# Will this change to a Trainium2 kernel pass its check?

The kernel runs 3 model parts in a row (unet, mamba780, pythia1b) on the 8 cores of one Trainium2 chip. It is written with Tile and Bass and kept as a source tree under src/, which a build step joins into one file. The check builds it, runs it in the instruction-level simulator with the race detector on, and compares the outputs with a reference. The source before the change passes.

## The change

~~~diff
--- a/src/common/consts.py
+++ b/src/common/consts.py
@@ -12,10 +12,10 @@
     ("nsel", "const", 3168, (96, 6), BF),
     ("pswap", "const", 3200, (128, 128), F32),
     ("dtap", "const", 5184, (128, 5, 4, 128), BF),
-    ("ga", "act", 33408, (128, 128), F32),
-    ("gb", "act", 33920, (128, 128), F32),
-    ("rsel", "act", 34432, (10, 3), BF),
-    ("gind", "act", 37504, (4, 128), F32),
+    ("rsel", "const", 1184, (10, 3), BF),
+    ("ga", "late", 10752, (128, 128), F32),
+    ("gb", "late", 11264, (128, 128), F32),
+    ("gind", "late", 11776, (4, 128), F32),
 ]
 NEG = -(2.0**100)
 def diagonal(nc, t, width, fill, shift=0):
@@ -65,5 +65,8 @@
     by_half = s.headsel[:].rearrange("h a (b e) -> h a b e", b=2)
     g.affine_select(out=by_half, in_=by_half, compare_op=OP.not_equal, fill=1.0, base=0, pattern=[[-2, 3], [-1, 2], [0, 64]], channel_multiplier=1)
     g.memset(s.dtrow[:], 0.0)
+    for t in (s.k0, s.k1, s.ks):
+        g.memset(t[64:65, :], 1.0)
+    g.memset(s.vaug[:, :, :, 64:65], 1.0)
     g.memset(s.vrow_p[:], 0.0)
 
--- a/src/common/exchange.py
+++ b/src/common/exchange.py
@@ -1,23 +1,25 @@
 from contextlib import contextmanager
 from src.common.types import GROUP
+LOCAL = 2
 @contextmanager
 def opened(k, outs, pieces):
-    with k.tc.collective(replica_groups=GROUP, shared_outs=outs, sems=pieces + 1) as cc:
+    with k.tc.collective(replica_groups=GROUP, shared_outs=outs, sems=pieces + LOCAL) as cc:
         yield cc
-def gather(k, cc, moves):
-    incs = [cc.remote_dma_broadcast_einops(out, in_, remote_sem=cc.sems[n], repeat=pattern, sizes=sizes, local_sem=cc.sems[-1])
-            for n, (out, in_, pattern, sizes) in enumerate(moves)]
-    finish(k, cc, moves, incs)
-def scatter(k, cc, moves):
-    incs = [cc.remote_dma_broadcast_einops(out, in_, remote_sem=cc.sems[n], rearrange=pattern, sizes=sizes, local_sem=cc.sems[-1])
-            for n, (out, in_, pattern, sizes) in enumerate(moves)]
-    finish(k, cc, moves, incs)
-def finish(k, cc, moves, incs):
+def exchange(k, cc, moves, form):
+    left, incs = k.nc.gpsimd.remote_dma_broadcast_local_sem_inc, []
+    for n, (out, in_, pattern, sizes) in enumerate(moves):
+        mine = cc.sems[n % LOCAL - LOCAL]
+        if n >= LOCAL:
+            cc.wait_inc(mine, left, acquire_for_writing=[moves[n - LOCAL][1]], block_collective=True)
+        incs.append(cc.remote_dma_broadcast_einops(out, in_, remote_sem=cc.sems[n], sizes=sizes, local_sem=mine, **{form: pattern}))
+    for n in range(max(0, len(moves) - LOCAL), len(moves)):
+        cc.wait_inc(cc.sems[n % LOCAL - LOCAL], left, acquire_for_writing=[moves[n][1]], block_collective=True)
     for n, inc in enumerate(incs):
         cc.wait_inc(cc.sems[n], inc, acquire=[moves[n][0]])
-    sources = list({id(m[1].tensor): m[1] for m in moves}.values())
-    cc.wait_inc(cc.sems[-1], k.nc.gpsimd.remote_dma_broadcast_local_sem_inc * len(moves), acquire_for_writing=[m[1] for m in moves] if len(sources) < len(moves) else sources,
-                block_collective=True)
+def gather(k, cc, moves):
+    exchange(k, cc, moves, "repeat")
+def scatter(k, cc, moves):
+    exchange(k, cc, moves, "rearrange")
 def channels(pieces, a, b, cols):
     rows = [a[32 * r : 32 * r + 32, 0:cols] for r in range(4)] + [b[:, 0:cols]]
     return [(pieces[r][:, :, 0:cols], rows[r], "R (p c) f -> S (R p) c f", dict(c=2, p=16)) for r in range(5)]
--- a/src/unet/attention.py
+++ b/src/unet/attention.py
@@ -3,20 +3,17 @@
 from src.common.vectors import head
 from src.unet.config import V_OWN
 from src.unet.intake import pieces
-MAX, NORM, COPY = {"s": 0, 0: 2, 1: 8}, {"s": 6, 0: 12, 1: 15}, {0: 14, 1: 17}
-ROW, EXP = {"s": 1, 0: 7, 1: 13}, {"s": (4, 5, 6, 7), 0: (9, 10, 12, 13), 1: (15, 16, 17, 18)}
-S1, TURN, S2 = {"s": (1, 2), 0: (5, 6, 10, 13), 1: (16, 17, 23, 24)}, {"s": 4, 0: 14, 1: 26}, {"s": (8, 9, 11, 12), 0: (18, 19, 21, 22), 1: (27, 28, 30, 31)}
-PV, XP = {"s": 15, 0: 25, 1: 32}, {"s": 20, 0: 29, 1: 33}
-PV_BANK, XP_BANK = {"s": 4, 0: 5, 1: 4}, {"s": 7, 0: 6, 1: 7}
 NT = {"s": 2, 0: 4, 1: 4}
 SLOT = {"s": 2, 0: 0, 1: 1}
+S1, TURN = {"s": (1, 2), 0: (4, 5, 10, 12), 1: (13, 15, 21, 23)}, {"s": 3, 0: 14, 1: 26}
+S2, PV, BACK = {"s": (6, 7, 8, 11), 0: (17, 18, 19, 22), 1: (27, 28, 29, 31)}, {"s": 20, 0: 25, 1: 32}, {"s": 24, 0: 30, 1: 33}
+BANK2 = {"s": (2, 3, 7, 2), 0: (3, 7, 2, 3), 1: (7, 2, 3, 7)}
+BANKP = {"s": 4, 0: 5, 1: 4}
+ROW, EXP = {"s": 1, 0: 7, 1: 14}, {"s": (2, 3, 4, 6), 0: (9, 10, 11, 12), 1: (15, 16, 17, 18)}
+MAX, NORM, COPY = {"s": (1, 2), 0: (3, 4, 5, 6), 1: (7, 8, 11, 12)}, {"s": 10, 0: 14, 1: 17}, {0: 15, 1: 18}
 class Heads:
     def __init__(self, s):
-        own = [slice(0, 64), slice(64, 128)]
-        self.q = {"s": s.qs[:], 0: s.qo[own[0]], 1: s.qo[own[1]]}
-        self.k = {"s": s.ks[:], 0: s.ko[own[0]], 1: s.ko[own[1]]}
-        self.row = {"s": s.negrow[0:1, 0, :], 0: s.negrow[0:1, 1, :], 1: s.negrow[64:65, 0, :]}
-        self.one = {"s": s.ones[0:1, :], 0: s.ones[0:1, :], 1: s.ones[64:65, :]}
+        self.q, self.k = {"s": s.qs, 0: s.q0, 1: s.q1}, {"s": s.ks, 0: s.k0, 1: s.k1}
         self.pt = {"s": s.pt0, 0: s.pt1, 1: s.pt0}
         self.tok = {"s": s.mixtoks, 0: s.mixtok0, 1: s.mixtok1}
         self.mix = {"s": s.mixs, 0: s.mix0, 1: s.mix1}
@@ -25,82 +22,76 @@
     x = pieces(k, "a")
     def first(h, tt, free):
         t.wait_ge(k.dve, free)
-        t.matmul(k.bank(tt % 2), lhsT=hd.q[h][:, 128 * tt : 128 * tt + 128], rhs=hd.k[h], start=True, stop=True).then_inc(k.pe, 1)
-    def values(pair):
-        for tt in (2 * pair, 2 * pair + 1):
-            for c in range(10):
-                m = t.matmul(k.bank(4 + pair, 128, 192, 192 * (tt % 2)), lhsT=x[c % 5][:, c // 5, 128 * tt : 128 * tt + 128], rhs=s.wqkv[:, c, V_OWN : V_OWN + 192],
-                             start=c == 0, stop=c == 9)
-        m.then_inc(k.pe, 1)
+        t.matmul(k.bank(tt % 2), lhsT=hd.q[h][0:64, 128 * tt : 128 * tt + 128], rhs=hd.k[h][0:64], start=True, stop=True).then_inc(k.pe, 1)
+    def values(tt):
+        for c in range(10):
+            m = t.matmul(k.bank(4 + tt // 2, 128, 192, 192 * (tt % 2)), lhsT=x[c % 5][:, c // 5, 128 * tt : 128 * tt + 128], rhs=s.wqkv[:, c, V_OWN : V_OWN + 192],
+                         start=c == 0, stop=c == 9)
+        if tt % 2:
+            m.then_inc(k.pe, 1)
     def turn(h):
-        t.wait_ge(k.dve, MAX[h] + NT[h])
+        t.wait_ge(k.dve, MAX[h][-1])
         for tt in range(NT[h]):
             m = t.matmul(k.bank(6, 1, 128, 128 * tt), lhsT=s.negm[:, 4 * SLOT[h] + tt : 4 * SLOT[h] + tt + 1], rhs=s.ident[:], start=True, stop=True)
         m.then_inc(k.pe, 1)
     def second(h, rt, free):
-        n = 128 * NT[h]
         t.wait_ge(k.act, free)
-        t.matmul(k.bank(2 + rt % 2, 128, n), lhsT=hd.k[h][:, 128 * rt : 128 * rt + 128], rhs=hd.q[h][:, 0:n], start=True, stop=False)
-        t.matmul(k.bank(2 + rt % 2, 128, n), lhsT=hd.one[h], rhs=hd.row[h][:, 0:n], start=False, stop=True).then_inc(k.pe, 1)
+        t.matmul(k.bank(BANK2[h][rt], 128, 128 * NT[h]), lhsT=hd.k[h][:, 128 * rt : 128 * rt + 128], rhs=hd.q[h][:], start=True, stop=True).then_inc(k.pe, 1)
     def mix(h):
         t.wait_ge(k.act, EXP[h][3])
         for tt in range(NT[h]):
             for rt in range(4):
-                m = t.matmul(k.bank(PV_BANK[h], 128, 65, 66 * tt), lhsT=hd.pt[h][:, rt, 128 * tt : 128 * tt + 128], rhs=s.vaug[:, rt, SLOT[h], 0:65], start=rt == 0, stop=rt == 3)
+                m = t.matmul(k.bank(BANKP[h], 128, 65, 66 * tt), lhsT=hd.pt[h][:, rt, 128 * tt : 128 * tt + 128], rhs=s.vaug[:, rt, SLOT[h], 0:65], start=rt == 0, stop=rt == 3)
         m.then_inc(k.pe, 1)
     def back(h):
-        t.wait_ge(k.dve, NORM[h] + 2)
+        t.wait_ge(k.dve, NORM[h])
         for tt in range(NT[h]):
-            m = t.matmul(k.bank(XP_BANK[h], 64, 128, 128 * tt), lhsT=hd.tok[h][:, tt, :], rhs=s.ident[:], start=True, stop=True)
+            m = t.matmul(k.bank(BANKP[h], 64, 128, 128 * tt), lhsT=hd.tok[h][:, tt, :], rhs=s.ident[:], start=True, stop=True)
         m.then_inc(k.pe, 1)
-    first("s", 0, 0), first("s", 1, 0), values(0), turn("s")
-    first(0, 0, 1), first(0, 1, 2), values(1)
-    second("s", 0, ROW["s"] + 1), second("s", 1, ROW["s"] + 1), first(0, 2, 3), second("s", 2, 4), second("s", 3, 5), first(0, 3, 4)
-    turn(0), mix("s"), first(1, 0, 5), first(1, 1, 6)
-    second(0, 0, ROW[0] + 1), second(0, 1, ROW[0] + 1), back("s"), second(0, 2, 9), second(0, 3, 10), first(1, 2, 9), first(1, 3, 10)
-    mix(0), turn(1)
-    second(1, 0, ROW[1] + 1), second(1, 1, ROW[1] + 1), back(0), second(1, 2, 15), second(1, 3, 16)
-    mix(1), back(1)
+    first("s", 0, 0), first("s", 1, 0), values(0), turn("s"), first(0, 0, 1), first(0, 1, 2)
+    second("s", 0, 1), second("s", 1, 1), second("s", 2, 1), values(1), first(0, 2, 3), second("s", 3, 2), first(0, 3, 4)
+    values(2), first(1, 0, 5), turn(0), first(1, 1, 6), values(3)
+    second(0, 0, 7), second(0, 1, 7), second(0, 2, 7), mix("s"), first(1, 2, 7), second(0, 3, 9), first(1, 3, 8), back("s")
+    mix(0), turn(1), second(1, 0, 14), second(1, 1, 14), second(1, 2, 14), back(0), second(1, 3, 15), mix(1), back(1)
 def scalar_engine(k, hd):
     s, a = k.s, k.nc.scalar
-    def values(pair, pe):
+    def values(half, pe):
         a.wait_ge(k.pe, pe)
-        a.copy(s.vaug[:, 2 * pair : 2 * pair + 2, :, 0:64], k.bank(4 + pair, 128, 384).rearrange("p (t h e) -> p t h e", t=2, h=3)).then_inc(k.act, 1)
+        a.copy(s.vaug[:, 2 * half : 2 * half + 2, :, 0:64], k.bank(4 + half, 128, 384).rearrange("p (t h e) -> p t h e", t=2, h=3)).then_inc(k.act, 1)
     def row(h):
         a.wait_ge(k.pe, TURN[h])
-        a.copy(hd.row[h][:, 0 : 128 * NT[h]], k.bank(6, 1, 128 * NT[h])).then_inc(k.act, 1)
-    def exps(h, rts):
+        a.copy(hd.q[h][64:65, :], k.bank(6, 1, 128 * NT[h])).then_inc(k.act, 1)
+    def exps(h, *rts):
         for rt in rts:
             a.wait_ge(k.pe, S2[h][rt])
-            a.activation(hd.pt[h][:, rt, 0 : 128 * NT[h]], k.bank(2 + rt % 2, 128, 128 * NT[h]), FN.Exp, scale=0.125).then_inc(k.act, 1)
-    values(0, 3), row("s"), values(1, 7), exps("s", range(4)), row(0), exps(0, (0, 1))
-    a.wait_ge(k.pe, XP["s"])
-    a.activation(s.mixs[:], k.bank(7, 64, 256), FN.Identity, bias=head(s, "bv_sh")[0:64]).then_inc(k.act, 1)
-    exps(0, (2, 3)), row(1), exps(1, range(4))
+            a.activation(hd.pt[h][:, rt, 0 : 128 * NT[h]], k.bank(BANK2[h][rt], 128, 128 * NT[h]), FN.Exp, scale=0.125).then_inc(k.act, 1)
+    row("s"), exps("s", 0, 1, 2), values(0, 9), exps("s", 3), row(0), values(1, 16), exps(0, 0, 1, 2, 3)
+    a.wait_ge(k.pe, BACK["s"])
+    a.activation(s.mixs[:], k.bank(4, 64, 256), FN.Identity, bias=head(s, "bv_sh")[0:64]).then_inc(k.act, 1)
+    row(1), exps(1, 0, 1, 2, 3)
 def vector_engine(k, hd):
     s, v = k.s, k.nc.vector
-    def maxima(h):
-        for tt in range(NT[h]):
+    def maxima(h, *tts):
+        for tt in tts:
             v.wait_ge(k.pe, S1[h][tt])
             v.reduce_max(s.negm[:, 4 * SLOT[h] + tt : 4 * SLOT[h] + tt + 1], k.bank(tt % 2), axis=X, negate=True).then_inc(k.dve, 1)
     def norm(h):
         n = NT[h]
-        o, rec = k.bank(PV_BANK[h], 128, 66 * n).rearrange("p (t e) -> p t e", e=66), s.rec[:, 4 * SLOT[h] : 4 * SLOT[h] + n]
+        o, rec = k.bank(BANKP[h], 128, 66 * n).rearrange("p (t e) -> p t e", e=66), s.rec[:, 4 * SLOT[h] : 4 * SLOT[h] + n]
         v.wait_ge(k.pe, PV[h])
         v.reciprocal(rec, o[:, :, 64]).then_inc(k.dve, 1)
-        v.wait_ge(k.dve, NORM[h] + 1)
+        v.wait_ge(k.dve, NORM[h] - 1)
         v.tensor_tensor(hd.tok[h][:], o[:, :, 0:64], rec.unsqueeze(2).broadcast_to([128, n, 64]), OP.mult).then_inc(k.dve, 1)
     def copy(h):
-        v.wait_ge(k.pe, XP[h])
-        v.tensor_scalar(hd.mix[h][:], k.bank(XP_BANK[h], 64), head(s, "bv_own")[64 * h : 64 * h + 64], None, OP.add).then_inc(k.dve, 1)
-    maxima("s"), maxima(0), norm("s"), maxima(1), norm(0), copy(0), norm(1), copy(1)
+        v.wait_ge(k.pe, BACK[h])
+        v.tensor_scalar(hd.mix[h][:], k.bank(BANKP[h], 64), head(s, "bv_own")[64 * h : 64 * h + 64], None, OP.add).then_inc(k.dve, 1)
+    maxima("s", 0, 1), maxima(0, 0, 1, 2, 3), maxima(1, 0, 1), norm("s"), maxima(1, 2, 3), norm(0), copy(0), norm(1), copy(1)
 def attend(k, loads):
     s = k.s
     hd = Heads(s)
-    k.nc.gpsimd.memset(s.vaug[:, :, :, 64:65], 1.0)
     with exchange.opened(k, [s.mixs_all[:], s.mix0_all[:], s.mix1_all[:]], 3) as cc:
-        every = [s.qs[:], s.qo[:], s.ks[:], s.ko[:], s.negm[:], s.negrow[:], s.vaug[:], s.pt0[:], s.pt1[:], s.mixtoks[:], s.mixtok0[:], s.mixtok1[:], s.ones[:], s.ident[:], s.rec[:], s.vu[:]]
-        done = {(k.pe, 7): [*(p[:] for p in pieces(k, "a")), s.wqkv[:]], (k.pe, 33): every, (k.act, 11): [s.mixs[:]], (k.act, 18): every,
+        every = [*(x[:] for x in (*hd.q.values(), *hd.k.values(), *hd.tok.values(), s.pt0, s.pt1, s.negm, s.vaug, s.ident, s.rec, s.vu))]
+        done = {(k.pe, 16): [*(p[:] for p in pieces(k, "a")), s.wqkv[:]], (k.pe, 33): every, (k.act, 13): [s.mixs[:]], (k.act, 18): every,
                 (k.dve, 15): [s.mix0[:]], (k.dve, 18): [s.mix1[:], *every, *k.whole(0, 2, 4, 5, 6, 7)]}
         with k.tc.tile_critical(name="unet_attention", done=done):
             stream.issue(k, done, loads, [(k.pe, 3)])
--- a/src/unet/plan.py
+++ b/src/unet/plan.py
@@ -22,13 +22,14 @@
     ("qtmp", "act", 30976, (64, 256), F32),
     ("nrm", "act", 32000, (128, 32), F32),
     ("xt", "act", 32128, (128, 4, 160), BF),
-    ("qo", "act", 33408, (128, 512), BF),
-    ("ko", "act", 34432, (128, 512), BF),
-    ("ks", "act", 35456, (64, 512), BF),
-    ("qs", "act", 36480, (64, 256), BF),
-    ("negm", "act", 36992, (128, 12), BF),
-    ("rec", "act", 37024, (128, 12), F32),
-    ("negrow", "act", 37120, (128, 2, 512), BF),
+    ("q0", "act", 33408, (65, 512), BF),
+    ("q1", "act", 34432, (65, 512), BF),
+    ("qs", "act", 35456, (65, 256), BF),
+    ("k0", "act", 35968, (65, 512), BF),
+    ("k1", "act", 36992, (65, 512), BF),
+    ("ks", "act", 38016, (65, 512), BF),
+    ("negm", "act", 39040, (128, 12), BF),
+    ("rec", "act", 39072, (128, 12), F32),
     ("vaug", "act", 39168, (128, 4, 3, 66), BF),
     ("y0a", "act", 33408, (128, 512), BF),
     ("y0b", "act", 34432, (32, 512), BF),
--- a/src/unet/qkv.py
+++ b/src/unet/qkv.py
@@ -7,8 +7,8 @@
     nc, s = k.nc, k.s
     v, a = nc.vector, nc.scalar
     h = pieces(k, "a")
-    done = {(k.pe, 3): [*(p[:] for p in h), s.wqkv[:], *k.whole(0, 2)], (k.act, 2): [s.ks[:], s.ko[:], s.vu[:], *k.whole(0)],
-            (k.dve, 3): [s.qs[:], s.qo[:], s.qtmp[:], s.hsel[:], s.vu[:], *k.whole(0, 2)]}
+    done = {(k.pe, 3): [*(p[:] for p in h), s.wqkv[:], *k.whole(0, 2)], (k.act, 3): [s.ks[:], s.k0[:], s.k1[:], s.vu[:], *k.whole(0)],
+            (k.dve, 4): [s.qs[:], s.q0[:], s.q1[:], s.qtmp[:], s.hsel[:], s.vu[:], *k.whole(0, 2)]}
     with k.tc.tile_critical(name="unet_qkv", done=done):
         stream.issue(k, done, loads, [(k.pe, 1)])
         for r, piece in enumerate(h):
@@ -18,13 +18,17 @@
                 if r == 4:
                     m.then_inc(k.pe, 1)
         a.wait_ge(k.pe, 1)
-        a.activation(s.ks[:], k.bank(0)[64:128], FN.Identity, bias=head(s, "bk_sh")[0:64]).then_inc(k.act, 1)
+        a.activation(s.ks[0:64], k.bank(0)[64:128], FN.Identity, bias=head(s, "bk_sh")[0:64]).then_inc(k.act, 1)
         a.wait_ge(k.pe, 2)
-        a.activation(s.ko[:], k.bank(1), FN.Identity, bias=head(s, "bk_own")).then_inc(k.act, 1)
+        for n, dst in enumerate((s.k0, s.k1)):
+            rows = slice(64 * n, 64 * n + 64)
+            a.activation(dst[0:64], k.bank(1)[rows], FN.Identity, bias=head(s, "bk_own")[rows]).then_inc(k.act, 1)
         v.wait_ge(k.pe, 1)
         v.tensor_scalar(s.qtmp[:], k.bank(0, 64, 256, 256), s.hsel[0:64, 1:2], head(s, "bq_sh")[0:64], OP.mult, OP.add).then_inc(k.dve, 1)
         v.wait_ge(k.dve, 1)
-        v.scalar_tensor_tensor(s.qs[:], k.bank(0, 64, 256), s.hsel[0:64, 0:1], s.qtmp[:], OP.mult, OP.add).then_inc(k.dve, 1)
+        v.scalar_tensor_tensor(s.qs[0:64], k.bank(0, 64, 256), s.hsel[0:64, 0:1], s.qtmp[:], OP.mult, OP.add).then_inc(k.dve, 1)
         v.wait_ge(k.pe, 3)
-        v.tensor_scalar(s.qo[:], k.bank(2), head(s, "bq_own"), None, OP.add).then_inc(k.dve, 1)
+        for n, dst in enumerate((s.q0, s.q1)):
+            rows = slice(64 * n, 64 * n + 64)
+            v.tensor_scalar(dst[0:64], k.bank(2)[rows], head(s, "bq_own")[rows], None, OP.add).then_inc(k.dve, 1)
 
~~~

## Review

The change moves constants, places ga, gb and gind in "late", rewrites exchange.py and reorders unet attention. This look asks how src/common/consts.py places and fills its tiles.

~~~text
$ cat -n src/common/consts.py | sed -n '1,75p'
1	from src.common.types import BF, F32, OP
2	TENSORS = [
3	    ("ident", "const", 0, (128, 128), BF),
4	    ("identf", "const", 256, (128, 128), F32),
5	    ("ones", "const", 768, (128, 128), BF),
6	    ("onesf", "const", 1024, (128, 8), F32),
7	    ("qsel", "const", 1056, (128, 32), BF),
8	    ("epsc", "const", 1120, (128, 2), F32),
9	    ("mhalf", "const", 1152, (128, 1), F32),
10	    ("negmask", "const", 1376, (128, 128), BF),
11	    ("sel", "const", 1632, (96, 6, 128), BF),
12	    ("nsel", "const", 3168, (96, 6), BF),
13	    ("pswap", "const", 3200, (128, 128), F32),
14	    ("dtap", "const", 5184, (128, 5, 4, 128), BF),
15	    ("ga", "act", 33408, (128, 128), F32),
16	    ("gb", "act", 33920, (128, 128), F32),
17	    ("rsel", "act", 34432, (10, 3), BF),
18	    ("gind", "act", 37504, (4, 128), F32),
19	]
20	NEG = -(2.0**100)
21	def diagonal(nc, t, width, fill, shift=0):
22	    nc.gpsimd.affine_select(out=t, in_=t, compare_op=OP.not_equal, fill=fill, base=-shift, pattern=[[-1, width]], channel_multiplier=1)
23	def first(k):
24	    nc, s = k.nc, k.s
25	    g = nc.gpsimd
26	    g.memset(s.ident[:], 0.0)
27	    diagonal(nc, s.ident[:], 128, 1.0)
28	    g.memset(s.gind[:], 0.0)
29	    by_group = s.gind[:].rearrange("g (a b c) -> g a b c", a=4, b=4)
30	    g.affine_select(out=by_group, in_=by_group, compare_op=OP.not_equal, fill=1.0, base=0, pattern=[[0, 4], [-1, 4], [0, 8]], channel_multiplier=1)
31	    g.memset(s.identf[:], 0.0)
32	    diagonal(nc, s.identf[:], 128, 1.0)
33	    g.memset(s.mhalf[:], -0.5)
34	    g.memset(s.epsc[:, 0:1], 0.0)
35	    g.memset(s.epsc[:, 1:2], 1e-6)
36	    g.memset(s.vrow_h[:], 0.0)
37	    nc.tensor.matmul(k.bank(7, 128, 128), lhsT=s.gind[:], rhs=s.gind[:], start=True, stop=True)
38	    nc.vector.tensor_scalar(s.ga[:], k.bank(7, 128, 128), 1.0 / 40, None, OP.mult)
39	    nc.vector.tensor_scalar(s.gb[:], k.bank(7, 128, 128), 1.0 / 160, None, OP.mult)
40	def second(k):
41	    nc, s = k.nc, k.s
42	    g = nc.gpsimd
43	    g.memset(s.qsel[:], 0.0)
44	    for quarter in range(4):
45	        diagonal(nc, s.qsel[:], 32, 1.0, 32 * quarter)
46	    g.memset(s.rsel[:], 0.0)
47	    for n, row in ((0, 2), (0, 3), (1, 6)):
48	        g.affine_select(out=s.rsel[:, n : n + 1], in_=s.rsel[:, n : n + 1], compare_op=OP.not_equal, fill=1.0, base=-row, pattern=[[0, 1]], channel_multiplier=1)
49	def third(k):
50	    nc, s = k.nc, k.s
51	    g = nc.gpsimd
52	    g.memset(s.ones[:], 1.0)
53	    g.memset(s.onesf[:], 1.0)
54	    g.memset(s.negmask[:], 0.0)
55	    g.affine_select(out=s.negmask[:], in_=s.negmask[:], compare_op=OP.is_ge, fill=NEG, base=0, pattern=[[1, 128]], channel_multiplier=-1)
56	    g.memset(s.sel[:], 0.0)
57	    g.memset(s.nsel[:], 0.0)
58	    for part in range(3):
59	        g.affine_select(out=s.sel[:], in_=s.sel[:], compare_op=OP.not_equal, fill=1.0, base=-32 * part, pattern=[[-1, 6], [0, 128]], channel_multiplier=1)
60	        g.affine_select(out=s.nsel[:], in_=s.nsel[:], compare_op=OP.not_equal, fill=-1.0, base=-32 * part, pattern=[[-1, 6]], channel_multiplier=1)
61	    g.memset(s.pswap[:], 0.0)
62	    diagonal(nc, s.pswap[:, 0:32], 32, -1.0, 32)
63	    diagonal(nc, s.pswap[:, 32:64], 32, 1.0, 0)
64	    g.memset(s.headsel[:], 0.0)
65	    by_half = s.headsel[:].rearrange("h a (b e) -> h a b e", b=2)
66	    g.affine_select(out=by_half, in_=by_half, compare_op=OP.not_equal, fill=1.0, base=0, pattern=[[-2, 3], [-1, 2], [0, 64]], channel_multiplier=1)
67	    g.memset(s.dtrow[:], 0.0)
68	    g.memset(s.vrow_p[:], 0.0)
~~~

The lines showed first, second and third as the fillers, with the memsets of third at lines 52 to 68 and the tile offsets at lines 3 to 18, the region sizes not shown. This look asks which tiles carry which region and offset, to find who shares bytes with rsel at 1184 and with late 10752 to 11776.

~~~text
$ grep -rnE '^ +\(\"[a-z0-9_]+\", \"(const|late)\"|\"late\"|\"const\"|consts\.(first|second|third)|\"act\", (3[3-9]|4)' src
src/mamba/plan.py:9:    *[(f"xf{n}", "late", 2560 + 1536 * n, (128, 2, 384), BF) for n in range(5)],
src/mamba/plan.py:10:    *[(f"mgall{n}", "late", 6144 * (n % 2), (128, 8, 384), BF) for n in range(3)],
src/mamba/plan.py:24:    ("dtv", "act", 34720, (96, 384), F32),
src/mamba/plan.py:25:    ("run", "act", 36256, (96, 384), F32),
src/mamba/plan.py:26:    ("rem", "act", 37792, (96, 384), F32),
src/mamba/plan.py:27:    ("hi", "act", 39328, (96, 384), BF),
src/mamba/plan.py:28:    ("rt", "act", 40096, (128, 8), F32),
src/mamba/plan.py:29:    ("dtt", "act", 40128, (128, 3, 6), F32),
src/mamba/plan.py:30:    ("pexp", "act", 40224, (96, 6, 24), BF),
src/mamba/plan.py:31:    ("gate24", "act", 40512, (128, 3, 24), F32),
src/mamba/plan.py:32:    ("xres24", "late", 10240, (24, 192), BF),
src/mamba/plan.py:33:    ("ones96", "late", 10624, (96, 384), F32),
src/mamba/plan.py:47:    ("wtmp", "act", 33792, (128, 384), F32),
src/mamba/plan.py:48:    ("msq", "act", 35328, (128, 384), BF),
src/mamba/plan.py:49:    ("ssrow", "act", 36096, (128, 3), F32),
src/mamba/plan.py:50:    ("ssall", "act", 36128, (128, 8, 3), F32),
src/mamba/plan.py:51:    ("r2", "act", 36224, (128, 6), F32),
src/pythia/plan.py:12:    ("yg", "const", 5184, (24, 2048), BF),
src/pythia/plan.py:13:    ("lst", "const", 9280, (24, 4, 6), F32),
src/pythia/plan.py:14:    ("lmv", "const", 9376, (24, 4), F32),
src/pythia/plan.py:18:    ("pn", "act", 36288, (24, 1536), BF),
src/pythia/plan.py:19:    ("hm", "act", 39360, (128, 16, 24), BF),
src/schedule.py:14:    consts.first(k)
src/schedule.py:15:    consts.second(k)
src/schedule.py:21:    consts.third(k)
src/common/arena.py:8:    "late": (148640, 12288),
src/common/arena.py:9:    "const": (160928, 10752),
src/common/consts.py:3:    ("ident", "const", 0, (128, 128), BF),
src/common/consts.py:4:    ("identf", "const", 256, (128, 128), F32),
src/common/consts.py:5:    ("ones", "const", 768, (128, 128), BF),
src/common/consts.py:6:    ("onesf", "const", 1024, (128, 8), F32),
src/common/consts.py:7:    ("qsel", "const", 1056, (128, 32), BF),
src/common/consts.py:8:    ("epsc", "const", 1120, (128, 2), F32),
src/common/consts.py:9:    ("mhalf", "const", 1152, (128, 1), F32),
src/common/consts.py:10:    ("negmask", "const", 1376, (128, 128), BF),
src/common/consts.py:11:    ("sel", "const", 1632, (96, 6, 128), BF),
src/common/consts.py:12:    ("nsel", "const", 3168, (96, 6), BF),
src/common/consts.py:13:    ("pswap", "const", 3200, (128, 128), F32),
src/common/consts.py:14:    ("dtap", "const", 5184, (128, 5, 4, 128), BF),
src/common/consts.py:15:    ("ga", "act", 33408, (128, 128), F32),
(67 lines in all)
~~~

The grep showed late at size 12288 in src/common/arena.py line 8 and const at 10752 in line 9, and ones96 at late 10624 and mgall1 at late 6144 in src/mamba/plan.py, both over ga, gb and gind; it was cut short. This look asks in which order src/schedule.py runs the stages and where consts.third stands against qkv and attention.

~~~text
$ cat -n src/schedule.py | sed -n '1,75p'
1	from src import loads
2	from src.common import consts, stream, vectors
3	from src.mamba import intake as m_in, output as m_out, project as m_pr, ssd, steps, tail as m_tail
4	from src.pythia import cache, heads, intake as p_in, output as p_out
5	from src.unet import attention as u_at, conv, intake as u_in, proj, qkv as u_qkv
6	def run(k):
7	    with k.tc.manual_schedule():
8	        unet(k)
9	        mamba(k)
10	        pythia(k)
11	def unet(k):
12	    stream.now(k, "first_loads", loads.start(k))
13	    stream.now(k, "unet_vectors", vectors.residues(k), k.nc.scalar)
14	    consts.first(k)
15	    consts.second(k)
16	    k.read_index()
17	    stream.now(k, "unet_biases", vectors.heads(k))
18	    u_in.intake(k)
19	    conv.first(k, loads.conv0(k))
20	    stream.now(k, "mamba_vectors", vectors.mamba(k))
21	    consts.third(k)
22	    vectors.turn_heads(k)
23	    cache.turn_keys(k, 0, 4, (4, 5))
24	    conv.second(k, loads.conv1(k))
25	    stream.now(k, "pythia_vectors", vectors.pythia(k))
26	    vectors.turn_mamba(k)
27	    m_pr.taps(k)
28	    cache.turn_keys(k, 4, 8, (4, 5))
29	    u_qkv.project(k, loads.qkv(k))
30	    u_at.attend(k, loads.scores(k))
31	    steps.prepare(k)
32	    vectors.turn_pythia(k)
33	    cache.turn_keys(k, 8, 12, (4, 5))
34	    proj.output(k, loads.proj(k))
35	def mamba(k):
36	    m_in.local_moves(k)
37	    m_pr.project(k, loads.project(k))
38	    m_tail.tail(k, loads.tail(k))
39	    ssd.gate(k, 0)
40	    m_out.tail(k, loads.down(k, 0, 1))
41	    p_in.receive(k)
42	    ssd.gate(k, 1)
43	    ssd.gate(k, 2)
44	    ssd.grams(k)
45	def pythia(k):
46	    p_in.norm(k, loads.norm(k))
47	    for a in range(2):
48	        ssd.pair(k, a)
49	        m_out.send(k, a)
50	    m_out.part(k, 0)
51	    ssd.pair(k, 2)
52	    m_out.send(k, 2)
53	    heads.heads(k)
54	    p_in.residual(k)
55	    p_out.down(k)
56	    m_out.part(k, 1)
57	    m_out.part(k, 2)
58	    p_out.finish(k)
59	    m_out.finish(k)
~~~

This look asks how src/common/arena.py turns region and offset into a tile, and whether overlap between tiles is tracked there.

~~~text
$ cat -n src/common/arena.py | sed -n '1,70p'
1	from types import SimpleNamespace
2	from src.common.types import BF, F32, P
3	TOTAL = 212480
4	ZONES = {
5	    "w_unet": (0, 34560),
6	    "w_mamba": (34560, 36256),
7	    "w_pythia": (70816, 77824),
8	    "late": (148640, 12288),
9	    "const": (160928, 10752),
10	    "act": (171680, 40800),
11	}
12	SIZE = {BF: 2, F32: 4}
13	def width(shape, dtype):
14	    n = SIZE[dtype]
15	    for d in shape[1:]:
16	        n *= d
17	    return n
18	def place(nc, plans):
19	    nc.alloc_sbuf_tensor("slab_head", [P, 8], F32)
20	    base = nc.sbuf_base + (-nc.sbuf_base) % 128
21	    nc.alloc_sbuf_tensor("slab", [P, (TOTAL + 128) // 4], F32)
22	    s = SimpleNamespace()
23	    for name, zone, offset, shape, dtype in (row for plan in plans for row in plan):
24	        start, size = ZONES[zone]
25	        assert offset % 32 == 0 and offset + width(shape, dtype) <= size, (name, offset, width(shape, dtype), size)
26	        setattr(s, name, nc.alloc_sbuf_tensor_at(name, list(shape), dtype, offset=base + start + offset))
27	    return s
28	def banks(nc):
29	    out = []
30	    for b in (0, 2):
31	        pair = nc.alloc_psum_tensor(f"bank{b}", [P, 1024], F32)
32	        out += [(pair, 0), (pair, 512)]
33	    return out + [(nc.alloc_psum_tensor(f"bank{b}", [P, 512], F32), 0) for b in range(4, 8)]
~~~

src/schedule.py line 21 puts consts.third after conv.first and before conv.second (24), while qkv is at 29 and attend at 30; src/common/arena.py places tiles at fixed bytes, with its assert checking zone size. This look asks which tiles of src/unet/plan.py lie over bytes 33408 to 40752 of act.

~~~text
$ cat -n src/unet/plan.py | sed -n '1,70p'
1	from src.common.types import BF, F32
2	TENSORS = [
3	    ("wc1", "w_unet", 0, (128, 3, 10, 160), BF),
4	    ("wc2", "w_unet", 9600, (128, 3, 10, 160), BF),
5	    ("wqkv", "w_unet", 19200, (128, 10, 576), BF),
6	    ("wo0", "w_unet", 30720, (64, 8, 160), BF),
7	    ("wo1", "late", 0, (64, 8, 160), BF),
8	    ("wos", "w_unet", 33280, (64, 4, 160), BF),
9	    *[(f"ha{n}", "act", 2048 * n, (128, 2, 512), BF) for n in range(5)],
10	    *[(f"hb{n}", "act", 10240 + 2048 * n, (128, 2, 512), BF) for n in range(5)],
11	    ("mix0_all", "w_unet", 4096, (64, 8, 512), BF),
12	    ("mix1_all", "act", 10240, (64, 8, 512), BF),
13	    ("mixs_all", "act", 18432, (64, 8, 256), BF),
14	    ("x1a", "act", 22528, (128, 512), F32),
15	    ("x1b", "act", 24576, (32, 512), F32),
16	    ("x0a", "act", 26624, (128, 512), BF),
17	    ("x0b", "act", 27648, (32, 512), BF),
18	    ("x0q", "act", 28672, (128, 128), BF),
19	    ("hla", "act", 28928, (128, 512), BF),
20	    ("hlb", "act", 29952, (32, 512), BF),
21	    ("pb", "act", 30976, (128, 512), BF),
22	    ("qtmp", "act", 30976, (64, 256), F32),
23	    ("nrm", "act", 32000, (128, 32), F32),
24	    ("xt", "act", 32128, (128, 4, 160), BF),
25	    ("qo", "act", 33408, (128, 512), BF),
26	    ("ko", "act", 34432, (128, 512), BF),
27	    ("ks", "act", 35456, (64, 512), BF),
28	    ("qs", "act", 36480, (64, 256), BF),
29	    ("negm", "act", 36992, (128, 12), BF),
30	    ("rec", "act", 37024, (128, 12), F32),
31	    ("negrow", "act", 37120, (128, 2, 512), BF),
32	    ("vaug", "act", 39168, (128, 4, 3, 66), BF),
33	    ("y0a", "act", 33408, (128, 512), BF),
34	    ("y0b", "act", 34432, (32, 512), BF),
35	    ("y0tok", "act", 35456, (128, 4, 160), BF),
36	    ("pt0", "late", 2560, (128, 4, 512), BF),
37	    ("pt1", "late", 6656, (128, 4, 512), BF),
38	    ("mixtok0", "w_unet", 0, (128, 4, 64), BF),
39	    ("mixtok1", "w_unet", 512, (128, 4, 64), BF),
40	    ("mixtoks", "w_unet", 1024, (128, 2, 64), BF),
41	    ("mix0", "w_unet", 1280, (64, 512), BF),
42	    ("mix1", "w_unet", 2304, (64, 512), BF),
43	    ("mixs", "w_unet", 3328, (64, 256), BF),
44	]
~~~

src/unet/plan.py showed pt1 at late 6656, width 4 x 512 x 2 = 4096, so it ends at 10752 where ga starts, and vaug unmoved at act 39168. Hazards: early memsets over act bytes of k0, k1, ks, vaug; rsel at const 1184; exchange's local semaphores; attention waits. Which tiles start at act 34000 or above, or near const 1184?

~~~text
$ grep -rnE '"act", (3[4-9]|4[0-9])[0-9]{3}|"const", (10|11|12|13)[0-9]{2},|"act", (base|[a-z(])|\("?f?"?(vrow_|dtrow|headsel|kin|kt)' src
src/mamba/plan.py:24:    ("dtv", "act", 34720, (96, 384), F32),
src/mamba/plan.py:25:    ("run", "act", 36256, (96, 384), F32),
src/mamba/plan.py:26:    ("rem", "act", 37792, (96, 384), F32),
src/mamba/plan.py:27:    ("hi", "act", 39328, (96, 384), BF),
src/mamba/plan.py:28:    ("rt", "act", 40096, (128, 8), F32),
src/mamba/plan.py:29:    ("dtt", "act", 40128, (128, 3, 6), F32),
src/mamba/plan.py:30:    ("pexp", "act", 40224, (96, 6, 24), BF),
src/mamba/plan.py:31:    ("gate24", "act", 40512, (128, 3, 24), F32),
src/mamba/plan.py:48:    ("msq", "act", 35328, (128, 384), BF),
src/mamba/plan.py:49:    ("ssrow", "act", 36096, (128, 3), F32),
src/mamba/plan.py:50:    ("ssall", "act", 36128, (128, 8, 3), F32),
src/mamba/plan.py:51:    ("r2", "act", 36224, (128, 6), F32),
src/pythia/plan.py:10:    ("kt", "w_pythia", 65536, (128, 2, 24, 128), BF),
src/pythia/plan.py:18:    ("pn", "act", 36288, (24, 1536), BF),
src/pythia/plan.py:19:    ("hm", "act", 39360, (128, 16, 24), BF),
src/common/consts.py:6:    ("onesf", "const", 1024, (128, 8), F32),
src/common/consts.py:7:    ("qsel", "const", 1056, (128, 32), BF),
src/common/consts.py:8:    ("epsc", "const", 1120, (128, 2), F32),
src/common/consts.py:9:    ("mhalf", "const", 1152, (128, 1), F32),
src/common/consts.py:10:    ("negmask", "const", 1376, (128, 128), BF),
src/common/consts.py:17:    ("rsel", "act", 34432, (10, 3), BF),
src/common/consts.py:18:    ("gind", "act", 37504, (4, 128), F32),
src/common/vectors.py:3:    ("vrow_u", "const", 3712, (10, 160), BF),
src/common/vectors.py:13:    ("vrow_t", "w_pythia", 36864, (4, 640), BF),
src/common/vectors.py:14:    ("vrow_p", "w_pythia", 38144, (80, 128), BF),
src/common/vectors.py:15:    ("vrow_g", "w_pythia", 38400, (3, 128), BF),
src/common/vectors.py:16:    ("vrow_h", "w_pythia", 38656, (6, 128), BF),
src/common/vectors.py:18:    ("dtrow", "w_pythia", 38944, (3, 96), BF),
src/common/vectors.py:19:    ("headsel", "w_pythia", 39168, (6, 3, 128), F32),
src/unet/plan.py:26:    ("ko", "act", 34432, (128, 512), BF),
src/unet/plan.py:27:    ("ks", "act", 35456, (64, 512), BF),
src/unet/plan.py:28:    ("qs", "act", 36480, (64, 256), BF),
src/unet/plan.py:29:    ("negm", "act", 36992, (128, 12), BF),
src/unet/plan.py:30:    ("rec", "act", 37024, (128, 12), F32),
src/unet/plan.py:31:    ("negrow", "act", 37120, (128, 2, 512), BF),
src/unet/plan.py:32:    ("vaug", "act", 39168, (128, 4, 3, 66), BF),
src/unet/plan.py:34:    ("y0b", "act", 34432, (32, 512), BF),
src/unet/plan.py:35:    ("y0tok", "act", 35456, (128, 4, 160), BF),
~~~

In the change, mix("s") on k.pe follows second(0, 2, 7) and waits for EXP["s"][3], 6, while values(1, 16) is the eighth increment of k.act. This look asks how the source before the change ordered values(1) before the mix that reads s.vaug.

~~~text
$ cat -n src/unet/attention.py | sed -n '1,75p'
1	from src.common import exchange, stream
2	from src.common.types import FN, OP, X
3	from src.common.vectors import head
4	from src.unet.config import V_OWN
5	from src.unet.intake import pieces
6	MAX, NORM, COPY = {"s": 0, 0: 2, 1: 8}, {"s": 6, 0: 12, 1: 15}, {0: 14, 1: 17}
7	ROW, EXP = {"s": 1, 0: 7, 1: 13}, {"s": (4, 5, 6, 7), 0: (9, 10, 12, 13), 1: (15, 16, 17, 18)}
8	S1, TURN, S2 = {"s": (1, 2), 0: (5, 6, 10, 13), 1: (16, 17, 23, 24)}, {"s": 4, 0: 14, 1: 26}, {"s": (8, 9, 11, 12), 0: (18, 19, 21, 22), 1: (27, 28, 30, 31)}
9	PV, XP = {"s": 15, 0: 25, 1: 32}, {"s": 20, 0: 29, 1: 33}
10	PV_BANK, XP_BANK = {"s": 4, 0: 5, 1: 4}, {"s": 7, 0: 6, 1: 7}
11	NT = {"s": 2, 0: 4, 1: 4}
12	SLOT = {"s": 2, 0: 0, 1: 1}
13	class Heads:
14	    def __init__(self, s):
15	        own = [slice(0, 64), slice(64, 128)]
16	        self.q = {"s": s.qs[:], 0: s.qo[own[0]], 1: s.qo[own[1]]}
17	        self.k = {"s": s.ks[:], 0: s.ko[own[0]], 1: s.ko[own[1]]}
18	        self.row = {"s": s.negrow[0:1, 0, :], 0: s.negrow[0:1, 1, :], 1: s.negrow[64:65, 0, :]}
19	        self.one = {"s": s.ones[0:1, :], 0: s.ones[0:1, :], 1: s.ones[64:65, :]}
20	        self.pt = {"s": s.pt0, 0: s.pt1, 1: s.pt0}
21	        self.tok = {"s": s.mixtoks, 0: s.mixtok0, 1: s.mixtok1}
22	        self.mix = {"s": s.mixs, 0: s.mix0, 1: s.mix1}
23	def tensor_engine(k, hd):
24	    s, t = k.s, k.nc.tensor
25	    x = pieces(k, "a")
26	    def first(h, tt, free):
27	        t.wait_ge(k.dve, free)
28	        t.matmul(k.bank(tt % 2), lhsT=hd.q[h][:, 128 * tt : 128 * tt + 128], rhs=hd.k[h], start=True, stop=True).then_inc(k.pe, 1)
29	    def values(pair):
30	        for tt in (2 * pair, 2 * pair + 1):
31	            for c in range(10):
32	                m = t.matmul(k.bank(4 + pair, 128, 192, 192 * (tt % 2)), lhsT=x[c % 5][:, c // 5, 128 * tt : 128 * tt + 128], rhs=s.wqkv[:, c, V_OWN : V_OWN + 192],
33	                             start=c == 0, stop=c == 9)
34	        m.then_inc(k.pe, 1)
35	    def turn(h):
36	        t.wait_ge(k.dve, MAX[h] + NT[h])
37	        for tt in range(NT[h]):
38	            m = t.matmul(k.bank(6, 1, 128, 128 * tt), lhsT=s.negm[:, 4 * SLOT[h] + tt : 4 * SLOT[h] + tt + 1], rhs=s.ident[:], start=True, stop=True)
39	        m.then_inc(k.pe, 1)
40	    def second(h, rt, free):
41	        n = 128 * NT[h]
42	        t.wait_ge(k.act, free)
43	        t.matmul(k.bank(2 + rt % 2, 128, n), lhsT=hd.k[h][:, 128 * rt : 128 * rt + 128], rhs=hd.q[h][:, 0:n], start=True, stop=False)
44	        t.matmul(k.bank(2 + rt % 2, 128, n), lhsT=hd.one[h], rhs=hd.row[h][:, 0:n], start=False, stop=True).then_inc(k.pe, 1)
45	    def mix(h):
46	        t.wait_ge(k.act, EXP[h][3])
47	        for tt in range(NT[h]):
48	            for rt in range(4):
49	                m = t.matmul(k.bank(PV_BANK[h], 128, 65, 66 * tt), lhsT=hd.pt[h][:, rt, 128 * tt : 128 * tt + 128], rhs=s.vaug[:, rt, SLOT[h], 0:65], start=rt == 0, stop=rt == 3)
50	        m.then_inc(k.pe, 1)
51	    def back(h):
52	        t.wait_ge(k.dve, NORM[h] + 2)
53	        for tt in range(NT[h]):
54	            m = t.matmul(k.bank(XP_BANK[h], 64, 128, 128 * tt), lhsT=hd.tok[h][:, tt, :], rhs=s.ident[:], start=True, stop=True)
55	        m.then_inc(k.pe, 1)
56	    first("s", 0, 0), first("s", 1, 0), values(0), turn("s")
57	    first(0, 0, 1), first(0, 1, 2), values(1)
58	    second("s", 0, ROW["s"] + 1), second("s", 1, ROW["s"] + 1), first(0, 2, 3), second("s", 2, 4), second("s", 3, 5), first(0, 3, 4)
59	    turn(0), mix("s"), first(1, 0, 5), first(1, 1, 6)
60	    second(0, 0, ROW[0] + 1), second(0, 1, ROW[0] + 1), back("s"), second(0, 2, 9), second(0, 3, 10), first(1, 2, 9), first(1, 3, 10)
61	    mix(0), turn(1)
62	    second(1, 0, ROW[1] + 1), second(1, 1, ROW[1] + 1), back(0), second(1, 2, 15), second(1, 3, 16)
63	    mix(1), back(1)
64	def scalar_engine(k, hd):
65	    s, a = k.s, k.nc.scalar
66	    def values(pair, pe):
67	        a.wait_ge(k.pe, pe)
68	        a.copy(s.vaug[:, 2 * pair : 2 * pair + 2, :, 0:64], k.bank(4 + pair, 128, 384).rearrange("p (t h e) -> p t h e", t=2, h=3)).then_inc(k.act, 1)
69	    def row(h):
70	        a.wait_ge(k.pe, TURN[h])
71	        a.copy(hd.row[h][:, 0 : 128 * NT[h]], k.bank(6, 1, 128 * NT[h])).then_inc(k.act, 1)
72	    def exps(h, rts):
73	        for rt in rts:
74	            a.wait_ge(k.pe, S2[h][rt])
75	            a.activation(hd.pt[h][:, rt, 0 : 128 * NT[h]], k.bank(2 + rt % 2, 128, 128 * NT[h]), FN.Exp, scale=0.125).then_inc(k.act, 1)
~~~

The tile list showed act tiles starting from 34000 in mamba, pythia, consts and unet plans. Old attention ran values(1) ahead of every exp of "s", so EXP 7 may have covered it. Which lines write ones96, and which callers open collectives?

~~~text
$ grep -rnE 's\.(ones96|xres24|ga|gb|gind|rsel)\b|opened\(|exchange\.(gather|scatter)\(|cc\.sems|mgall\{|"ones96"|collective\(' src
src/mamba/intake.py:9:    nc.gpsimd.memset(s.ones96[:], 1.0)
src/mamba/intake.py:15:    nc.sync.dma_start(out=s.xres24[:], in_=k.y0d[CUT:T, mine])
src/mamba/output.py:7:    with exchange.opened(k, [s.mg24all[:], s.ss24all[:]], 2) as cc:
src/mamba/output.py:8:        exchange.gather(k, cc, [(s.mg24all[:], s.mg24[:].rearrange("p n t -> p (n t)"), "R p f -> S p R f", None), (s.ss24all[:], s.ss24[:], "R p f -> S (R p) f", None)])
src/mamba/output.py:9:    done = {(k.pe, 2): [s.mg24all[:], s.ss24all[:], s.onesf[:], s.wmo[:]], (k.dve, 2): [s.y1t[:], s.r24[:], s.xres24[:], *k.whole(6, 7)], (k.pool, 1): [s.r24[:], s.mhalf[:]]}
src/mamba/output.py:21:        nc.vector.scalar_tensor_tensor(s.y1t[:], k.bank(6, TAIL, OUT), s.r24[:, 1:2], s.xres24[:], OP.mult, OP.add).then_inc(k.dve, 1)
src/mamba/output.py:23:    dst = getattr(k.s, f"mgall{a}")
src/mamba/output.py:24:    with exchange.opened(k, [dst[:]], 1) as cc:
src/mamba/output.py:25:        exchange.gather(k, cc, [(dst[:], k.s.mloc[:, a, :], "R p f -> S p R f", None)])
src/mamba/output.py:28:    x = getattr(s, f"mgall{a}")
src/mamba/output.py:41:    with exchange.opened(k, [s.ssall[:]], 1) as cc:
src/mamba/output.py:42:        exchange.gather(k, cc, [(s.ssall[:], s.ssrow[:], "R p f -> S p R f", None)])
src/mamba/output.py:43:    with exchange.opened(k, [rows], 1) as cc:
src/mamba/output.py:54:        exchange.gather(k, cc, [(rows, s.y1[:], "R p a c -> S p a (R c)", None)])
src/mamba/project.py:86:            (k.dve, 27): [*x, s.xg[:], s.gamf[:], s.u[:], s.rem[:], s.run[:], s.parts[:], s.hi[:], s.rt[:], s.rbc[:], s.gate24[:], s.ones96[:], s.dtc[:], *k.whole(0, 4, 5, 6, 7)],
src/mamba/plan.py:10:    *[(f"mgall{n}", "late", 6144 * (n % 2), (128, 8, 384), BF) for n in range(3)],
src/mamba/plan.py:33:    ("ones96", "late", 10624, (96, 384), F32),
src/mamba/steps.py:18:    v.tensor_tensor_scan(s.run[:], s.ones96[:], s.rem[:], 0.0, OP.mult, OP.add).then_inc(k.dve, 1)
src/pythia/intake.py:9:    with exchange.opened(k, [dst], 1) as cc:
src/pythia/intake.py:10:        exchange.gather(k, cc, [(dst, s.y1t[:], "R p f -> S p R f", None)])
src/pythia/output.py:7:    with exchange.opened(k, [s.parts8[:]], 1) as cc:
src/pythia/output.py:19:        exchange.scatter(k, cc, [(s.parts8[:], s.part[:], "R p (S f) -> S p R f", None)])
src/pythia/output.py:24:    with exchange.opened(k, [dst], 1) as cc:
src/pythia/output.py:34:        exchange.gather(k, cc, [(dst, s.res[:], "R p f -> S p R f", None)])
src/common/consts.py:28:    g.memset(s.gind[:], 0.0)
src/common/consts.py:29:    by_group = s.gind[:].rearrange("g (a b c) -> g a b c", a=4, b=4)
src/common/consts.py:37:    nc.tensor.matmul(k.bank(7, 128, 128), lhsT=s.gind[:], rhs=s.gind[:], start=True, stop=True)
src/common/consts.py:38:    nc.vector.tensor_scalar(s.ga[:], k.bank(7, 128, 128), 1.0 / 40, None, OP.mult)
src/common/consts.py:39:    nc.vector.tensor_scalar(s.gb[:], k.bank(7, 128, 128), 1.0 / 160, None, OP.mult)
src/common/consts.py:46:    g.memset(s.rsel[:], 0.0)
src/common/consts.py:48:        g.affine_select(out=s.rsel[:, n : n + 1], in_=s.rsel[:, n : n + 1], compare_op=OP.not_equal, fill=1.0, base=-row, pattern=[[0, 1]], channel_multiplier=1)
src/common/exchange.py:4:def opened(k, outs, pieces):
src/common/exchange.py:5:    with k.tc.collective(replica_groups=GROUP, shared_outs=outs, sems=pieces + 1) as cc:
src/common/exchange.py:8:    incs = [cc.remote_dma_broadcast_einops(out, in_, remote_sem=cc.sems[n], repeat=pattern, sizes=sizes, local_sem=cc.sems[-1])
src/common/exchange.py:12:    incs = [cc.remote_dma_broadcast_einops(out, in_, remote_sem=cc.sems[n], rearrange=pattern, sizes=sizes, local_sem=cc.sems[-1])
src/common/exchange.py:17:        cc.wait_inc(cc.sems[n], inc, acquire=[moves[n][0]])
src/common/exchange.py:19:    cc.wait_inc(cc.sems[-1], k.nc.gpsimd.remote_dma_broadcast_local_sem_inc * len(moves), acquire_for_writing=[m[1] for m in moves] if len(sources) < len(moves) else sources,
src/common/groupnorm.py:18:    parts = [(k.s.ga, n[:, MV : MV + 3 : 2]), (k.s.gb, n[:, MV + 3 : MV + 6 : 2])]
src/common/groupnorm.py:41:    return [s.nrm[:], s.uvec[:], s.ga[:], s.gb[:], s.mhalf[:], s.identf[:], s.epsc[:]]
src/unet/proj.py:12:    with exchange.opened(k, [*(p[:] for p in xf), rows], 6) as cc:
(50 lines in all)
~~~

src/unet/attention.py line 49 reads s.vaug for rt 0 to 3, line 68 writes it in halves. This look asks in what order the old Activation engine stood at its tail, to compare the sequence that replaces it.

~~~text
$ cat -n src/unet/attention.py | sed -n '74,125p'
74	            a.wait_ge(k.pe, S2[h][rt])
75	            a.activation(hd.pt[h][:, rt, 0 : 128 * NT[h]], k.bank(2 + rt % 2, 128, 128 * NT[h]), FN.Exp, scale=0.125).then_inc(k.act, 1)
76	    values(0, 3), row("s"), values(1, 7), exps("s", range(4)), row(0), exps(0, (0, 1))
77	    a.wait_ge(k.pe, XP["s"])
78	    a.activation(s.mixs[:], k.bank(7, 64, 256), FN.Identity, bias=head(s, "bv_sh")[0:64]).then_inc(k.act, 1)
79	    exps(0, (2, 3)), row(1), exps(1, range(4))
80	def vector_engine(k, hd):
81	    s, v = k.s, k.nc.vector
82	    def maxima(h):
83	        for tt in range(NT[h]):
84	            v.wait_ge(k.pe, S1[h][tt])
85	            v.reduce_max(s.negm[:, 4 * SLOT[h] + tt : 4 * SLOT[h] + tt + 1], k.bank(tt % 2), axis=X, negate=True).then_inc(k.dve, 1)
86	    def norm(h):
87	        n = NT[h]
88	        o, rec = k.bank(PV_BANK[h], 128, 66 * n).rearrange("p (t e) -> p t e", e=66), s.rec[:, 4 * SLOT[h] : 4 * SLOT[h] + n]
89	        v.wait_ge(k.pe, PV[h])
90	        v.reciprocal(rec, o[:, :, 64]).then_inc(k.dve, 1)
91	        v.wait_ge(k.dve, NORM[h] + 1)
92	        v.tensor_tensor(hd.tok[h][:], o[:, :, 0:64], rec.unsqueeze(2).broadcast_to([128, n, 64]), OP.mult).then_inc(k.dve, 1)
93	    def copy(h):
94	        v.wait_ge(k.pe, XP[h])
95	        v.tensor_scalar(hd.mix[h][:], k.bank(XP_BANK[h], 64), head(s, "bv_own")[64 * h : 64 * h + 64], None, OP.add).then_inc(k.dve, 1)
96	    maxima("s"), maxima(0), norm("s"), maxima(1), norm(0), copy(0), norm(1), copy(1)
97	def attend(k, loads):
98	    s = k.s
99	    hd = Heads(s)
100	    k.nc.gpsimd.memset(s.vaug[:, :, :, 64:65], 1.0)
101	    with exchange.opened(k, [s.mixs_all[:], s.mix0_all[:], s.mix1_all[:]], 3) as cc:
102	        every = [s.qs[:], s.qo[:], s.ks[:], s.ko[:], s.negm[:], s.negrow[:], s.vaug[:], s.pt0[:], s.pt1[:], s.mixtoks[:], s.mixtok0[:], s.mixtok1[:], s.ones[:], s.ident[:], s.rec[:], s.vu[:]]
103	        done = {(k.pe, 7): [*(p[:] for p in pieces(k, "a")), s.wqkv[:]], (k.pe, 33): every, (k.act, 11): [s.mixs[:]], (k.act, 18): every,
104	                (k.dve, 15): [s.mix0[:]], (k.dve, 18): [s.mix1[:], *every, *k.whole(0, 2, 4, 5, 6, 7)]}
105	        with k.tc.tile_critical(name="unet_attention", done=done):
106	            stream.issue(k, done, loads, [(k.pe, 3)])
107	            tensor_engine(k, hd)
108	            scalar_engine(k, hd)
109	            vector_engine(k, hd)
110	        exchange.gather(k, cc, [(dst[:], src[:], "R p f -> S p R f", None) for dst, src in ((s.mixs_all, s.mixs), (s.mix0_all, s.mix0), (s.mix1_all, s.mix1))])
~~~

The exchange change waits on two local semaphores in turn, and its wait_inc calls come from the library; src/common/exchange.py is in the change. This look asks where lib/concourse defines wait_inc, block_collective and acquire_for_writing, so that the semantics of a repeated wait on one semaphore can be read.

~~~text
$ grep -rnE 'def wait_inc|block_collective|acquire_for_writing' lib/concourse
(library or docs, not printed)
~~~

The grep pointed to lib/concourse/tile.py lines 727 to 806 for wait_inc with block_collective and acquire_for_writing; the caller lines showed gathers with 1 to 3 moves and src/unet/proj.py line 12 opening 6 pieces. This look asks whether a wait between two sends on one local semaphore is allowed.

~~~text
$ cat -n lib/concourse/tile.py | sed -n '727,806p'
(library or docs, not printed)
~~~

src/unet/attention.py line 110 gathers three moves, and src/unet/proj.py line 12 opens 6 pieces, so the change gives them 5 and 8 semaphores. This look asks which moves and sources proj.py hands to exchange and whether its collective contains anything that could block the earlier waits on local sends.

~~~text
$ cat -n src/unet/proj.py | sed -n '1,60p'
1	from src.common import exchange, stream
2	from src.common.types import OP
3	from src.common.vectors import UNET
4	from src.unet.config import T
5	def output(k, loads):
6	    nc, s = k.nc, k.s
7	    t, v, a = nc.tensor, nc.vector, nc.scalar
8	    steps = [(s.wos[:, i, :], s.mixs_all[:].rearrange("p r f -> p (r f)")[:, i * T : i * T + T]) for i in range(4)]
9	    steps += [(w[:, r, :], mix[:, r, :]) for w, mix in ((s.wo0, s.mix0_all), (s.wo1, s.mix1_all)) for r in range(8)]
10	    xf = [getattr(s, f"xf{n}") for n in range(5)]
11	    rows = k.y0d[:, 0:1280].rearrange("(a p) c -> p a c", p=128)
12	    with exchange.opened(k, [*(p[:] for p in xf), rows], 6) as cc:
13	        done = {(k.pe, 2): [s.wos[:], s.wo0[:], s.wo1[:], s.mixs_all[:], s.mix0_all[:], s.mix1_all[:]], (k.pe, 5): [s.qsel[:], s.pb[:], s.ident[:]],
14	                (k.dve, 1): [s.y0a[:]], (k.dve, 2): [s.y0b[:], s.x1a[:], s.x1b[:], s.uvec[:], *k.whole(0, 2)], (k.act, 3): [s.y0tok[:], s.pb[:], *k.whole(2, 4, 5)]}
15	        with k.tc.tile_critical(name="unet_proj", done=done):
16	            stream.issue(k, done, loads, [(k.pe, 1)])
17	            for lo, hi in ((0, 4), (4, 12), (12, 20)):
18	                for n in range(lo, hi):
19	                    m = t.matmul(k.bank(2)[32 * (n % 4) : 32 * (n % 4) + 32], lhsT=steps[n][0][:, 4:160:5], rhs=steps[n][1], start=n < 4, stop=n >= 16)
20	                if hi == 20:
21	                    m.then_inc(k.pe, 1)
22	                for n in range(lo, hi):
23	                    for q in range(4):
24	                        m = t.matmul(k.bank(0)[32 * q : 32 * q + 32], lhsT=steps[n][0][:, q:160:5], rhs=steps[n][1], start=n == 0, stop=n == 19)
25	            m.then_inc(k.pe, 1)
26	            a.wait_ge(k.pe, 1)
27	            a.copy(s.pb[:], k.bank(2)).then_inc(k.act, 1)
28	            t.wait_ge(k.act, 1)
29	            t.matmul(k.bank(1, 32), lhsT=s.qsel[:], rhs=s.pb[:], start=True, stop=True).then_inc(k.pe, 1)
30	            for tile, (y, x1, ps) in enumerate(((s.y0a, s.x1a, k.bank(0)), (s.y0b, s.x1b, k.bank(1, 32)))):
31	                v.wait_ge(k.pe, 2 + tile)
32	                v.scalar_tensor_tensor(y[:], ps, s.uvec[0 : ps.shape[0], UNET.index("b_o"), tile : tile + 1], x1[:], OP.add, OP.add).then_inc(k.dve, 1)
33	            t.wait_ge(k.dve, 1)
34	            for g in range(4):
35	                m = t.matmul(k.bank(4, 128, 128, g * 128), lhsT=s.y0a[:, g * 128 : g * 128 + 128], rhs=s.ident[:], start=True, stop=True)
36	            m.then_inc(k.pe, 1)
37	            t.wait_ge(k.dve, 2)
38	            for g in range(4):
39	                m = t.matmul(k.bank(5, 128, 32, 32 * g), lhsT=s.y0b[:, g * 128 : g * 128 + 128], rhs=s.ident[0:32, 0:32], start=True, stop=True)
40	            m.then_inc(k.pe, 1)
41	            tok = s.y0tok[:].rearrange("p g (m r) -> p g r m", r=5)
42	            a.wait_ge(k.pe, 4)
43	            for g in range(4):
44	                m = a.copy(tok[:, g, 0:4, :], k.bank(4, 128, 128, g * 128).rearrange("p (r m) -> p r m", r=4))
45	            m.then_inc(k.act, 1)
46	            a.wait_ge(k.pe, 5)
47	            a.copy(tok[:, :, 4, :], k.bank(5, 128, 128).rearrange("p (g m) -> p g m", g=4)).then_inc(k.act, 1)
48	        exchange.gather(k, cc, [*exchange.channels(xf, s.y0a, s.y0b, 384), (rows, s.y0tok[:], "R p a c -> S p a (R c)", None)])
~~~

tile.py lines 737 to 782 allow an executing wait for a local slot's sends, and proj.py line 48 sends six moves, four from row blocks of y0a. No closed cycle was seen there; library limits on slots remain open. Does the check report the unordered write and read of s.vaug by values(1) and mix("s")?

## Verdict

1. The change moves constants, fills the ones rows of k0, k1 and ks and the ones column of vaug in consts.third, gives exchange two local semaphores, and reorders attention.
2. Memory: pt1 ends at late 6656 + 4096 = 10752, where ga starts; xt ends at act 32128 + 1280 = 33408; rsel at const 1184 ends before negmask at 1376. ones96 overlaps ga, but mamba/intake.py line 9 runs after attention (schedule.py lines 30 and 36). These placements likely hold.
3. Exchange: tile.py lines 737 to 782 allow a blocking wait on local sends, and these need no later send here. A limit on slots was not read and stays open.
4. Attention banks: before second("s", 3), bank 2 waits for act 2, its exp; before second(0, 0), (0, 1), (0, 2), act 7 covers exps 3, 4, 6; back("s") waits for dve 10. No cycle was found in these counts.
5. vaug: old line 76 ran values(1) as act 3, and mix("s") waited for 7, which covered it. The new Activation order is row 1, exps 2 to 4, values(0) 5, exp 6, row(0) 7, values(1) 8. mix("s") waits for 6, and the PE waits ahead of it reach 7.
6. mix("s") reads vaug[:, 2:4] (rt 2 and 3), written by act 8; no PE or DVE wait before it covers 8. That weighs most: a data race.

Forecast: data race.

## The check

~~~text
tile_stack_unet_mamba780_pythia1b.py: 32 modules, 1453 lines
E   concourse.bass_interp.WorkerRaceCondition: Worker process crashed during simulation: 1 (exit code 1), 2 (exit code 1), 3 (exit code 1), 4 (exit code 1), 5 (exit code 1), 6 (exit code 1), 7 (exit code 1), 8 (exit code 1)
E   Worker 1 raised bass_rust.RaceCondition: Single-core race (core 0)
E   READ(timed_kernel/vaug_165) without proper synchronization with prior op WRITE(timed_kernel/vaug_165) which is Activation instruction #37, but this READ is only synchronized with Activation instructions through #36.
E   Prior Instruction I-1339 : ACT TensorCopy wait:S[pe]>=50 out=[dt.bfloat16@timed_kernel/vaug_165_set+396:[[792, 128], [66, 6], [1, 64]]] in=[dt.float32@bank5_set:[[512, 128], [1, 384]]]  update:S[act]++1 layer=timed_kernel
E   Current Instruction I-1252 :  PE Matmult out=[dt.float32@bank4_set:[[512, 128], [1, 65]]] in=[dt.bfloat16@timed_kernel/vaug_165_set+528:[[792, 128], [1, 65]], dt.bfloat16@timed_kernel/pt0_169_set+1024:[[2048, 128], [1, 128]]] start_tensor_calc=False stop_tensor_calc=False tile_size=(128, 128) tile_position=(0, 0)  layer=timed_kernel
E   Prior WRITE AP: PhysicalAccessPattern(ap=[[792, 128], [66, 6], [1, 64]], offset=396, dtype=dt.bfloat16, dynamic_ap_info=None, memref='timed_kernel/vaug_165', memsetref='timed_kernel/vaug_165_set', shape_register=None, bass_ap=None)
E   Current READ AP: PhysicalAccessPattern(ap=[[792, 128], [1, 65]], offset=528, dtype=dt.bfloat16, dynamic_ap_info=None, memref='timed_kernel/vaug_165', memsetref='timed_kernel/vaug_165_set', shape_register=None, bass_ap=None)
E   Shadow view of prior WRITE:953
E   Shadow view of current READ:961
E   Prior Instruction Traceback:
E     File "test_sim_stack_unet_mamba780_pythia1b.py", line 1161, in test_tile_stack_unet_mamba780_pythia1b
E       _rtest()
E     File "test_sim_stack_unet_mamba780_pythia1b.py", line 867, in test_tile_stack_unet_mamba780_pythia1b
E       _ret = tile_stack_unet_mamba780_pythia1b_kernel(tc, ins, outs)
E     File "src/main.py:27, in tile_stack_unet_mamba780_pythia1b_kernel
E       schedule__run(k)
E     File "src/schedule.py:8, in schedule__run
E       schedule__unet(k)
E     File "src/schedule.py:30, in schedule__unet
E       unet_attention__attend(k, loads__scores(k))
E     File "src/unet/attention.py:99, in unet_attention__attend
E       unet_attention__scalar_engine(k, hd)
E     File "src/unet/attention.py:68, in unet_attention__scalar_engine
E       row("s"), exps("s", 0, 1, 2), values(0, 9), exps("s", 3), row(0), values(1, 16), exps(0, 0, 1, 2, 3)
E     File "src/unet/attention.py:60, in values
E       a.copy(s.vaug[:, 2 * half : 2 * half + 2, :, 0:64], k.bank(4 + half, 128, 384).rearrange("p (t h e) -> p t h e", t=2, h=3)).then_inc(k.act, 1)
E   Current Instruction Traceback:
E     File "test_sim_stack_unet_mamba780_pythia1b.py", line 1161, in test_tile_stack_unet_mamba780_pythia1b
E       _rtest()
E     File "test_sim_stack_unet_mamba780_pythia1b.py", line 867, in test_tile_stack_unet_mamba780_pythia1b
E       _ret = tile_stack_unet_mamba780_pythia1b_kernel(tc, ins, outs)
E     File "src/main.py:27, in tile_stack_unet_mamba780_pythia1b_kernel
E       schedule__run(k)
E     File "src/schedule.py:8, in schedule__run
E       schedule__unet(k)
E     File "src/schedule.py:30, in schedule__unet
E       unet_attention__attend(k, loads__scores(k))
E     File "src/unet/attention.py:98, in unet_attention__attend
E       unet_attention__tensor_engine(k, hd)
E     File "src/unet/attention.py:54, in unet_attention__tensor_engine
...
E     File "src/unet/attention.py:44, in mix
E       m = t.matmul(k.bank(unet_attention__BANKP[h], 128, 65, 66 * tt), lhsT=hd.pt[h][:, rt, 128 * tt : 128 * tt + 128], rhs=s.vaug[:, rt, unet_attention__SLOT[h], 0:65], start=rt == 0, stop=rt == 3)
E   caused by RuntimeError: in instruction I-1252: OpDebugInfo(OpDebugInfoData { op_name: None, tensorizer_id: None, filename: Some("tile_stack_unet_mamba780_pythia1b.py"), lineno: Some(977), bass_funcname: Some("unet_attention__tensor_engine.<locals>.mix"), kernel_name: Some("test_tile_stack_unet_mamba780_pythia1b:timed_kernel"), 
E   (The other workers' errors are in this exception's `raised`, and on stderr.)
1 failed
~~~

## Finding the cause

The check named Activation instruction 37, values(1) at src/unet/attention.py line 60, unordered with the matmul of mix at line 44, which answers the question with yes. This look asks which lines of the changed file use EXP and the counts of k.act.

~~~text
$ grep -rnE 'EXP|k\.act|vaug|values\(|second\(|mix\(' src/unet/attention.py
12:ROW, EXP = {"s": 1, 0: 7, 1: 14}, {"s": (2, 3, 4, 6), 0: (9, 10, 11, 12), 1: (15, 16, 17, 18)}
26:    def values(tt):
37:    def second(h, rt, free):
38:        t.wait_ge(k.act, free)
40:    def mix(h):
41:        t.wait_ge(k.act, EXP[h][3])
44:                m = t.matmul(k.bank(BANKP[h], 128, 65, 66 * tt), lhsT=hd.pt[h][:, rt, 128 * tt : 128 * tt + 128], rhs=s.vaug[:, rt, SLOT[h], 0:65], start=rt == 0, stop=rt == 3)
51:    first("s", 0, 0), first("s", 1, 0), values(0), turn("s"), first(0, 0, 1), first(0, 1, 2)
52:    second("s", 0, 1), second("s", 1, 1), second("s", 2, 1), values(1), first(0, 2, 3), second("s", 3, 2), first(0, 3, 4)
53:    values(2), first(1, 0, 5), turn(0), first(1, 1, 6), values(3)
54:    second(0, 0, 7), second(0, 1, 7), second(0, 2, 7), mix("s"), first(1, 2, 7), second(0, 3, 9), first(1, 3, 8), back("s")
55:    mix(0), turn(1), second(1, 0, 14), second(1, 1, 14), second(1, 2, 14), back(0), second(1, 3, 15), mix(1), back(1)
58:    def values(half, pe):
60:        a.copy(s.vaug[:, 2 * half : 2 * half + 2, :, 0:64], k.bank(4 + half, 128, 384).rearrange("p (t h e) -> p t h e", t=2, h=3)).then_inc(k.act, 1)
63:        a.copy(hd.q[h][64:65, :], k.bank(6, 1, 128 * NT[h])).then_inc(k.act, 1)
67:            a.activation(hd.pt[h][:, rt, 0 : 128 * NT[h]], k.bank(BANK2[h][rt], 128, 128 * NT[h]), FN.Exp, scale=0.125).then_inc(k.act, 1)
68:    row("s"), exps("s", 0, 1, 2), values(0, 9), exps("s", 3), row(0), values(1, 16), exps(0, 0, 1, 2, 3)
70:    a.activation(s.mixs[:], k.bank(4, 64, 256), FN.Identity, bias=head(s, "bv_sh")[0:64]).then_inc(k.act, 1)
93:        every = [*(x[:] for x in (*hd.q.values(), *hd.k.values(), *hd.tok.values(), s.pt0, s.pt1, s.negm, s.vaug, s.ident, s.rec, s.vu))]
94:        done = {(k.pe, 16): [*(p[:] for p in pieces(k, "a")), s.wqkv[:]], (k.pe, 33): every, (k.act, 13): [s.mixs[:]], (k.act, 18): every,
~~~

Line 41 is where mix takes its wait from EXP[h][3], and line 68 places values(1) as the eighth increment of k.act, which answers the question. PE values(3) at line 53 precedes mix("s") at line 54, so a wait for 8 likely closes no cycle. Does the check pass with that wait?

The message names an Activation write of vaug, instruction 37, and a PE matmul of mix that is synchronized with Activation through 36. Line 68 of src/unet/attention.py gives k.act the counts row("s") 1, exps 2 to 4, values(0) 5, exp 6, row(0) 7, values(1) 8. Line 41 lets mix("s") go at EXP["s"][3], which is 6, and the second calls ahead of it on line 54 wait for 7. So the read of vaug for rt 2 and 3 at line 44 has no order with the eighth increment, which writes that half at line 60. The change moved values(1) behind the exps of "s" and row(0), where the old order had it ahead of the exps, and kept a wait for the last exp alone.

~~~diff
--- a/src/unet/attention.py
+++ b/src/unet/attention.py
@@ -38,7 +38,7 @@
         t.wait_ge(k.act, free)
         t.matmul(k.bank(BANK2[h][rt], 128, 128 * NT[h]), lhsT=hd.k[h][:, 128 * rt : 128 * rt + 128], rhs=hd.q[h][:], start=True, stop=True).then_inc(k.pe, 1)
     def mix(h):
-        t.wait_ge(k.act, EXP[h][3])
+        t.wait_ge(k.act, max(EXP[h][3], 8))
         for tt in range(NT[h]):
             for rt in range(4):
                 m = t.matmul(k.bank(BANKP[h], 128, 65, 66 * tt), lhsT=hd.pt[h][:, rt, 128 * tt : 128 * tt + 128], rhs=s.vaug[:, rt, SLOT[h], 0:65], start=rt == 0, stop=rt == 3)
~~~

The check likely passes. mix("s") waits for 8, the count of values(1), which needs pe 16 from values(3), and that stands ahead of mix("s") on the PE. The waits of mix(0) and mix(1) stay at 12 and 18. A second fault behind this race remains possible.

~~~text
tile_stack_unet_mamba780_pythia1b.py: 32 modules, 1453 lines
Relative error of output 0 in the simulator: 3.061e-03
Relative error of output 1 in the simulator: 4.607e-03
Relative error of output 2 in the simulator: 5.397e-03
1 passed
~~~

## Why

In src/unet/attention.py the change moved Activation's values(1), the copy into s.vaug[:, 2:4], behind the exps of "s" and row(0), so its k.act increment went from third to eighth. mix("s") on the PE reads all four rt blocks of s.vaug, but it waited for EXP["s"][3], 6, and the second calls just ahead of it for 7. The check raised RaceCondition: the vaug read was synchronized with Activation only through #36, while the write was #37. The patch raised the wait of mix("s") alone, from 6 to 8, and that run passed, which bears the cause out.

In these versions the check failed where the k.act waits up to mix("s") stopped at 7, short of 8 for values(1), and passed where they reached at least that copy's count: 7 against 3 before the change, 8 against 8 after the patch.

Read before the verdict: src/common/consts.py:1-75, src/schedule.py:1-75, src/common/arena.py:1-70, src/unet/plan.py:1-70, src/unet/attention.py:1-75, src/unet/attention.py:74-125, lib/concourse/tile.py:727-806, src/unet/proj.py:1-60.
